# Will this change to a Trainium2 kernel pass its check?

The kernel runs 3 model parts in a row (lintf, moonenc, read2) on the 8 cores of one Trainium2 chip. It is written with Tile and Bass and kept as a source tree under src/, which a build step joins into one file. The check builds it, runs it in the instruction-level simulator with the race detector on, and compares the outputs with a reference. The source before the change passes.

## The change

~~~diff
--- a/src/lintf/merge.py
+++ b/src/lintf/merge.py
@@ -6,15 +6,14 @@
 from src.lintf.project import DONE
 from src.moonenc import config as MC
 from src.order import N
-ROWS, SUMS = (48, 96), (4, 2)
+ROWS, SUMS = (48, 96), (2, 4)
 PE, DV, AC = 4, 10, 4
 def halves(K, g):
     return [banks.bank(K.pairs, SUMS[g] + n)[: ROWS[g], :] for n in range(2)]
 def residual(K, g):
     pe, L, M, c, rows = K.pe, K.l, K.lm, K.c, ROWS[g]
     if g == 0:
-        pe.wait_ge(M.ac2, mix.AC)
-        pe.wait_ge(M.dv2, mix.DV)
+        pe.wait_ge(M.dv2, 2)
         for n in ("xo", "b_o"):
             pe.wait_ge(K.ring[N["l." + n] % RING], 16 * (N["l." + n] // RING + 1))
     else:
@@ -27,21 +26,24 @@
     pe, act, c = K.pe, K.act, K.c
     for n in ("l.b_mup", "m.g_a0", "m.g_m0", "m.g_a1", "m.g_m1"):
         pe.wait_ge(K.ring[N[n] % RING], 16 * (N[n] // RING + 1))
-    pe.wait_ge(K.lm.dv2, 2)
-    up, gains = banks.half(K.pairs, 2)[:, :8], banks.half(K.pairs, 3)[: MC.KP, :16]
+    up, gains = banks.half(K.pairs, 0)[:, :8], banks.half(K.pairs, 1)[: MC.KP, :16]
     vectors.turn(pe, c, up, C.VEC_UP, 1, 512, 4)
     vectors.turn(pe, c, gains, MC.VEC, 4, MC.D, MC.KB).then_inc(K.vec, 1)
     act.wait_ge(K.vec, 3)
     vectors.out(act, c.cols[:, C.B_UP : C.B_UP + 4], up, 1, 4).then_inc(K.vec, 1)
     vectors.out(act, c.cols[: MC.KP, MC.GAIN : MC.GAIN + 16], gains, 4, MC.KB).then_inc(K.vec, 1)
-def sums(K, g, n):
+def sums(K, g, n, part):
     pe, L, M = K.pe, K.l, K.lm
-    pe.wait_ge(M.land_mix[g], 16)
+    if n == part == 0:
+        pe.wait_ge(M.land_mix[g], 16)
     if g == n == 0:
-        for w in ("wo0", "wo1"):
-            pe.wait_ge(K.ring[N["l." + w] % RING], 16 * (N["l." + w] // RING + 1))
+        load = N[f"l.wo{part}"]
+        pe.wait_ge(K.ring[load % RING], 16 * (load // RING + 1))
     at = slice(512 * n, 512 * n + 512)
-    mm.chain(pe, halves(K, g)[n], [(L.mixA[:, r, : ROWS[g]], L.wo[:, r, at]) for r in range(8)], start=False).then_inc(M.pe3, 1)
+    pairs = [(L.mixA[:, r, : ROWS[g]], L.wo[:, r, at]) for r in range(4 * part, 4 * part + 4)]
+    last = mm.chain(pe, halves(K, g)[n], pairs, start=False, stop=part == 1)
+    if part:
+        last.then_inc(M.pe3, 1)
 def moments(K, g, n):
     dve, pool, L, M, rows, dv0 = K.dve, K.pool, K.l, K.lm, ROWS[g], g * DV
     st, mv = L.st[:rows, g], L.mv[:rows, g]
--- a/src/lintf/mix.py
+++ b/src/lintf/mix.py
@@ -4,7 +4,7 @@
 PE, DV, AC = 6, 5, 4
 TURNED_K = (range(3), range(3, 5))
 SLOTS = (range(3), range(3, 5))
-OUT, TURNED = (4, 6), (5, 7)
+SCORES, OUT, TURNED = (2, 4), (4, 6), (5, 7)
 def turned_k(K, g):
     pe, act, L, M = K.pe, K.act, K.l, K.lm
     tiles = TURNED_K[g]
@@ -19,20 +19,20 @@
     pe, L, M = K.pe, K.l, K.lm
     pe.wait_ge(M.dv1, DONE[g]["q"])
     if g:
-        pe.wait_ge(M.dv2, 2)
-        pe.wait_ge(K.vec, 5)
+        pe.wait_ge(M.dv2, DV)
+        pe.wait_ge(M.ac2, AC)
     for i in range(3):
         tok = slice((3 * g + i) * P, (3 * g + i + 1) * P)
         for h in range(2):
             rows = slice(64 * h, 64 * h + 64)
-            out = banks.bank(K.pairs, 2 + h)[:, i * P : (i + 1) * P]
+            out = banks.bank(K.pairs, SCORES[g] + h)[:, i * P : (i + 1) * P]
             m = pe.matmul(out, L.kT[rows, tok], L.qT[rows, tok], start=True, stop=True, skip_group_check=True)
             if i == 2:
                 m.then_inc(M.pe2, 1)
 def masked(K, g, h):
     dve, L, M = K.dve, K.l, K.lm
     dve.wait_ge(M.pe2, g * PE + 2 + h)
-    src = banks.bank(K.pairs, 2 + h)[:, : 3 * P].rearrange("p (i t) -> p i t", t=P)
+    src = banks.bank(K.pairs, SCORES[g] + h)[:, : 3 * P].rearrange("p (i t) -> p i t", t=P)
     mask = K.c.mask[:].unsqueeze(1).to_broadcast([P, 3, P])
     dve.tensor_tensor(L.A[:, h, 3 * g : 3 * g + 3, :], src, mask, OP.mult).then_inc(M.dv2, 1)
 def states(K, g):
--- a/src/lintf/mlp.py
+++ b/src/lintf/mlp.py
@@ -4,7 +4,7 @@
 from src.lintf import config as C
 from src.lintf import merge, mix
 from src.order import N
-DOWN = (7, 1, 7, 1, 7, 0)
+UP, DOWN = (2, 3, 6), (7, 1, 7, 1, 7, 0)
 def up(K, g):
     pe, act, L, M, c = K.pe, K.act, K.l, K.lm, K.c.cols
     i, n = C.PIECES[g // 2]
@@ -14,7 +14,7 @@
     rows = L.h2A[:, 1024 * i : 1024 * (i + n)].rearrange("p (s i j r) -> p j i s r", s=8, i=n, j=8)
     if g >= 2:
         pe.wait_ge(M.dv2 if g == 2 else M.hid, 2 * mix.DV if g == 2 else 2 * (g - 3) + 2)
-    acc = banks.bank(K.pairs, 4 + g % 3)
+    acc = banks.bank(K.pairs, UP[g % 3])
     for k in range(2):
         m = 2 * (g % 2) + k
         out = acc[:, k * n * P : (k + 1) * n * P].rearrange("p (i s r) -> p i s r", i=n, r=16)
@@ -44,6 +44,7 @@
 def send(K, p):
     pool, L, M = K.pool, K.l, K.lm
     i, n = C.SENDS[p]
+    pool.wait_ge(M.land_h3, 16)
     pool.wait_ge(M.pd, (i + n + 1) // 2)
     pool.wait_ge(M.pa, (i + n) // 2)
     dst, src = L.got[:, i : i + n, : C.NEXT], L.part[:, i : i + n, : C.NEXT]
--- a/src/lintf/program.py
+++ b/src/lintf/program.py
@@ -33,15 +33,15 @@
     project.elu_dve(K, 0, "q")
     project.v_out(K, 0)
     mix.scores(K, 0)
-    spin(0, 2)
+    merge.columns(K)
     for h in range(2):
         mix.masked(K, 0, h)
     mix.states(K, 0)
-    spin(0, 2)
+    spin(0, 1)
     mix.outputs(K, 0)
     mix.divided(K, 0)
     project.in_order(K)
-    spin(0, 5)
+    merge.residual(K, 0)
     mix.turned(K, 0)
 def crossed(K, spin):
     for n in "kq":
@@ -50,18 +50,18 @@
         project.elu_dve(K, 1, n)
     project.sums(K, 1, "v")
     project.v_out(K, 1)
-    merge.columns(K)
-    merge.residual(K, 0)
+    for n in range(2):
+        merge.sums(K, 0, n, 0)
     mix.turned_k(K, 1)
     mix.scores(K, 1)
     for h in range(2):
         mix.masked(K, 1, h)
     mix.states(K, 1)
-    merge.sums(K, 0, 0)
+    merge.sums(K, 0, 0, 1)
     merge.moments(K, 0, 0)
     mix.outputs(K, 1)
     mix.divided(K, 1)
-    merge.sums(K, 0, 1)
+    merge.sums(K, 0, 1, 1)
     mix.turned(K, 1)
     merge.moments(K, 0, 1)
     merge.normed(K, 0)
@@ -70,10 +70,11 @@
     merge.turned(K, 0)
     merge.spread(K, 0)
     K.act.preload_act_table(AF.Gelu_apprx_tanh)
-    spin(4, 4)
+    spin(6, 4)
 def last(K):
     for n in range(2):
-        merge.sums(K, 1, n)
+        for part in range(2):
+            merge.sums(K, 1, n, part)
         merge.moments(K, 1, n)
     for g in range(3):
         mlp.up(K, g)
--- a/src/lintf/project.py
+++ b/src/lintf/project.py
@@ -30,6 +30,7 @@
             pe.wait_ge(M.ac1, 9)
     else:
         pe.wait_ge(M.land_x, 16)
+        pe.wait_ge(K.vec, 5)
         if s == "v":
             pe.wait_ge(M.dv1, 28)
             pe.wait_ge(M.ac1, V[0])
--- a/src/order.py
+++ b/src/order.py
@@ -2,9 +2,9 @@
 REST = (
     "l.x0", "l.x1", "l.x2", "l.g_a", "l.b_a", "l.g_m", "l.b_m", "l.b_k", "l.b_q", "l.wk", "l.wq", "l.wv", "l.b_v", "l.wo0",
     "l.b_mup", "m.g_a0", "m.g_m0", "m.g_a1", "m.g_m1", "l.b_o", "l.b_mdown", "m.b_dn",
-    ("lm", "land_mix0", 16), ("lm", "out_mix0", 16), "l.wo1", "l.wu", "l.wd",
-    ("lm", "land_h1", 16), ("lm", "out_h0", 32), "r.tab0",
-    ("lm", "land_h3", 16), ("lm", "out_h1", 32), "m.wq0", "m.wk0", "m.wv0",
+    ("lm", "land_mix0", 16), ("lm", "out_mix0", 16), "l.wo1", "l.wu",
+    ("lm", "land_h1", 16), ("lm", "out_h0", 32), "l.wd",
+    ("lm", "land_h3", 16), ("lm", "out_h1", 32), "r.tab0", "m.wq0", "m.wk0", "m.wv0",
     ("lm", "land_p2", 16), ("lm", "out_p", 48), "m.wo0", "r.tab1",
     ("mm", "land_qkv0", 16), ("mm", "out_qkv0", 32), "m.up0", "m.b_up0", "m.dn0",
     ("mm", "land_mix0", 16), ("mm", "out_mix0", 16), "m.wq1", "m.wk1", "m.wv1", "r.tab2", ("mm", "peC", 3), "m.wo1", ("mm", "peC", 8), "m.up1", "m.b_up1",
~~~

## Review

No result is in yet. The change moves PSUM banks of scores, columns and residual sums, and reorders loads. What do the waits, increments and bank uses in src/lintf/merge.py look like before the change?

~~~text
$ cat -n src/lintf/merge.py | sed -n '1,80p'
1	from src.common import banks, exchange, mm, norm, vectors
2	from src.common.names import AF, OP
3	from src.common.stream import RING
4	from src.lintf import config as C
5	from src.lintf import mix
6	from src.lintf.project import DONE
7	from src.moonenc import config as MC
8	from src.order import N
9	ROWS, SUMS = (48, 96), (4, 2)
10	PE, DV, AC = 4, 10, 4
11	def halves(K, g):
12	    return [banks.bank(K.pairs, SUMS[g] + n)[: ROWS[g], :] for n in range(2)]
13	def residual(K, g):
14	    pe, L, M, c, rows = K.pe, K.l, K.lm, K.c, ROWS[g]
15	    if g == 0:
16	        pe.wait_ge(M.ac2, mix.AC)
17	        pe.wait_ge(M.dv2, mix.DV)
18	        for n in ("xo", "b_o"):
19	            pe.wait_ge(K.ring[N["l." + n] % RING], 16 * (N["l." + n] // RING + 1))
20	    else:
21	        pe.wait_ge(M.dv2, mix.DV + 2)
22	    for n, out in enumerate(halves(K, g)):
23	        at = slice(512 * n, 512 * n + 512)
24	        pairs = [(c.ones[0:1, :rows], c.rows[C.ROW_O : C.ROW_O + 1, at]), (c.ident[:96, :rows], L.xo[:, at])]
25	        mm.chain(pe, out, pairs, stop=False)
26	def columns(K):
27	    pe, act, c = K.pe, K.act, K.c
28	    for n in ("l.b_mup", "m.g_a0", "m.g_m0", "m.g_a1", "m.g_m1"):
29	        pe.wait_ge(K.ring[N[n] % RING], 16 * (N[n] // RING + 1))
30	    pe.wait_ge(K.lm.dv2, 2)
31	    up, gains = banks.half(K.pairs, 2)[:, :8], banks.half(K.pairs, 3)[: MC.KP, :16]
32	    vectors.turn(pe, c, up, C.VEC_UP, 1, 512, 4)
33	    vectors.turn(pe, c, gains, MC.VEC, 4, MC.D, MC.KB).then_inc(K.vec, 1)
34	    act.wait_ge(K.vec, 3)
35	    vectors.out(act, c.cols[:, C.B_UP : C.B_UP + 4], up, 1, 4).then_inc(K.vec, 1)
36	    vectors.out(act, c.cols[: MC.KP, MC.GAIN : MC.GAIN + 16], gains, 4, MC.KB).then_inc(K.vec, 1)
37	def sums(K, g, n):
38	    pe, L, M = K.pe, K.l, K.lm
39	    pe.wait_ge(M.land_mix[g], 16)
40	    if g == n == 0:
41	        for w in ("wo0", "wo1"):
42	            pe.wait_ge(K.ring[N["l." + w] % RING], 16 * (N["l." + w] // RING + 1))
43	    at = slice(512 * n, 512 * n + 512)
44	    mm.chain(pe, halves(K, g)[n], [(L.mixA[:, r, : ROWS[g]], L.wo[:, r, at]) for r in range(8)], start=False).then_inc(M.pe3, 1)
45	def moments(K, g, n):
46	    dve, pool, L, M, rows, dv0 = K.dve, K.pool, K.l, K.lm, ROWS[g], g * DV
47	    st, mv = L.st[:rows, g], L.mv[:rows, g]
48	    dve.wait_ge(M.pe3, g * PE + 1 + n)
49	    last = norm.moments(dve, st[:, n : n + 1], halves(K, g)[n], 512)
50	    if n == 0:
51	        return
52	    last.then_inc(M.dv3, 1)
53	    dve.wait_ge(M.dv3, dv0 + 1)
54	    dve.bn_aggr(mv, st).then_inc(M.dv3, 1)
55	    dve.wait_ge(M.dv3, dv0 + 2)
56	    dve.tensor_scalar(mv[:, 1:2], mv[:, 1:2], C.EPS, None, OP.add).then_inc(M.dv3, 1)
57	    pool.wait_ge(M.dv3, dv0 + 3)
58	    norm.inverse(pool, L.rstd[:rows, g : g + 1], mv[:, 1:2], K.c.half[:rows]).then_inc(M.po3, 1)
59	def normed(K, g):
60	    dve, act, L, M, rows, dv0 = K.dve, K.act, K.l, K.lm, ROWS[g], g * DV
61	    half, mean, rstd, nmr = halves(K, g), L.mv[:rows, g, 0:1], L.rstd[:rows, g : g + 1], L.nmr[:rows, g : g + 1]
62	    dve.wait_ge(M.po3, g + 1)
63	    norm.minus(dve, nmr, mean, rstd).then_inc(M.dv3, 1)
64	    if g:
65	        for e in (dve, act):
66	            e.wait_ge(M.pe3, PE)
67	    norm.center(dve, L.xh2[:rows, :512], half[0], mean, rstd).then_inc(M.dv3, 1)
68	    act.wait_ge(M.dv3, dv0 + 4)
69	    norm.center_act(act, L.xh2[:rows, 512:], half[1], nmr, rstd).then_inc(M.ac3, 1)
70	def turned(K, g):
71	    pe, act, dve, L, M, c, rows = K.pe, K.act, K.dve, K.l, K.lm, K.c.cols, ROWS[g]
72	    pe.wait_ge(M.dv3, g * DV + 5)
73	    pe.wait_ge(M.ac3, g * AC + 1)
74	    if g == 0:
75	        pe.wait_ge(M.dv1, DONE[1]["q"])
76	    x = L.xh2[:rows].rearrange("p (c j) -> p j c", j=8)
77	    for n, blocks in enumerate((range(5), range(5, 8))):
78	        out = banks.half(K.pairs, n)
79	        mm.turn(pe, K.c.ident, [(out[:, (j % 5) * rows : (j % 5 + 1) * rows], x[:, j, :]) for j in blocks]).then_inc(M.pe3, 1)
80	    for j in range(8):
~~~

That showed merge.residual, columns, sums, moments and turned with their waits: merge.turned writes halves 0 and 1 and columns waits dv2 at 2. How does the rest of merge.py end its use of those banks?

~~~text
$ cat -n src/lintf/merge.py | sed -n '80,150p'
80	    for j in range(8):
81	        at = (j % 5) * rows + rows - 48
82	        src = banks.half(K.pairs, j // 5)[:, at : at + 48].rearrange("p (i r) -> p i r", r=16)
83	        gain, bias = c[:, C.G_M[j] : C.G_M[j] + 1], c[:, C.B_M[j] : C.B_M[j] + 1]
84	        dst = L.h2[:, 3 * g : 3 * g + 3, j, :]
85	        if j < 5:
86	            dve.wait_ge(M.pe3, g * PE + 3)
87	            dve.tensor_scalar(dst, src, gain, bias, OP.mult, OP.add).then_inc(M.dv3, 1)
88	        else:
89	            act.wait_ge(M.pe3, g * PE + 4)
90	            act.activation(dst, src, AF.Identity, scale=gain, bias=bias).then_inc(M.ac3, 1)
91	def kept(K):
92	    K.act.wait_ge(K.lm.dv3, DV + 5)
93	    for n, src in enumerate(halves(K, 1)):
94	        K.act.activation(K.l.x2[:, 512 * n : 512 * n + 512], src, AF.Copy).then_inc(K.lm.ac3, 1)
95	def spread(K, g):
96	    pool, L, M = K.pool, K.l, K.lm
97	    pool.wait_ge(M.dv3, (g + 1) * DV)
98	    pool.wait_ge(M.ac3, (g + 1) * AC)
99	    for p in (2 * g, 2 * g + 1):
100	        i, n = C.PIECES[p]
101	        dst = L.h2A[:, 1024 * i : 1024 * (i + n)].rearrange("p (s f) -> p s f", s=8)
102	        src = L.h2[:, i : i + n].rearrange("p i j r -> p (i j r)")
103	        exchange.gather(pool, dst, src, getattr(M, f"land_h{p}"), getattr(M, f"out_h{g}"), "R p f -> S p R f")
~~~

Which banks does src/lintf/mix.py write and read in scores, states and outputs, and under which waits?

~~~text
$ cat -n src/lintf/mix.py | sed -n '1,80p'
1	from src.common import banks, exchange, mm
2	from src.common.names import AF, OP, P
3	from src.lintf.project import DONE, V
4	PE, DV, AC = 6, 5, 4
5	TURNED_K = (range(3), range(3, 5))
6	SLOTS = (range(3), range(3, 5))
7	OUT, TURNED = (4, 6), (5, 7)
8	def turned_k(K, g):
9	    pe, act, L, M = K.pe, K.act, K.l, K.lm
10	    tiles = TURNED_K[g]
11	    out = banks.half(K.pairs, 7)
12	    pe.wait_ge(M.dv1, DONE[g]["k"])
13	    pe.wait_ge(*((M.ac2, AC) if g else (M.dv1, 25)))
14	    mm.turn(pe, K.c.ident, [(out[:, n * P : (n + 1) * P], L.kT[:, c * P : (c + 1) * P]) for n, c in enumerate(tiles)]).then_inc(M.pe2, 1)
15	    act.wait_ge(M.pe2, g * PE + 1)
16	    dst = L.ktok[:, tiles[0] : tiles[-1] + 1, :].rearrange("p c e -> p (c e)")
17	    act.activation(dst, out[:, : len(tiles) * P], AF.Copy).then_inc(M.ac2, 1)
18	def scores(K, g):
19	    pe, L, M = K.pe, K.l, K.lm
20	    pe.wait_ge(M.dv1, DONE[g]["q"])
21	    if g:
22	        pe.wait_ge(M.dv2, 2)
23	        pe.wait_ge(K.vec, 5)
24	    for i in range(3):
25	        tok = slice((3 * g + i) * P, (3 * g + i + 1) * P)
26	        for h in range(2):
27	            rows = slice(64 * h, 64 * h + 64)
28	            out = banks.bank(K.pairs, 2 + h)[:, i * P : (i + 1) * P]
29	            m = pe.matmul(out, L.kT[rows, tok], L.qT[rows, tok], start=True, stop=True, skip_group_check=True)
30	            if i == 2:
31	                m.then_inc(M.pe2, 1)
32	def masked(K, g, h):
33	    dve, L, M = K.dve, K.l, K.lm
34	    dve.wait_ge(M.pe2, g * PE + 2 + h)
35	    src = banks.bank(K.pairs, 2 + h)[:, : 3 * P].rearrange("p (i t) -> p i t", t=P)
36	    mask = K.c.mask[:].unsqueeze(1).to_broadcast([P, 3, P])
37	    dve.tensor_tensor(L.A[:, h, 3 * g : 3 * g + 3, :], src, mask, OP.mult).then_inc(M.dv2, 1)
38	def states(K, g):
39	    pe, act, L, M = K.pe, K.act, K.l, K.lm
40	    slots = SLOTS[g]
41	    act.wait_ge(K.made, 9)
42	    pe.wait_ge(M.ac2, g * AC + 1)
43	    pe.wait_ge(M.ac1, V[g])
44	    acc = banks.bank(K.pairs, 7)
45	    for s in slots:
46	        out = acc[:, (s - slots[0]) * 130 : (s - slots[0] + 1) * 130]
47	        last = mm.chain(pe, out, [(L.ktok[:, c, :], L.va[:, c].rearrange("p h e -> p (h e)")) for c in range(s + 1)])
48	    last.then_inc(M.pe2, 1)
49	    act.wait_ge(M.pe2, g * PE + 4)
50	    src = acc[:, : len(slots) * 130].rearrange("p (s e) -> p s e", e=130)
51	    for h in range(2):
52	        rows, cols = slice(64 * h, 64 * h + 64), slice(65 * h, 65 * h + 65)
53	        act.activation(L.state[rows, slots[0] : slots[-1] + 1, cols], src[rows, :, cols], AF.Copy).then_inc(M.ac2, 1)
54	def outputs(K, g):
55	    pe, L, M = K.pe, K.l, K.lm
56	    pe.wait_ge(M.dv2, g * DV + 2)
57	    pe.wait_ge(M.ac1, V[g])
58	    for i in range(3 * g, 3 * g + 3):
59	        tok = slice(i * P, (i + 1) * P)
60	        out = banks.bank(K.pairs, OUT[g])[:, (i % 3) * 130 : (i % 3 + 1) * 130]
61	        for h in range(2):
62	            last = mm.chain(pe, out[:, 65 * h : 65 * h + 65], [(L.A[:, h, i, :], L.va[:, i, h, :])], start=h == 0, stop=i == 0)
63	        if i in (1, 4):
64	            pe.wait_ge(M.ac2, g * AC + 3)
65	        if i:
66	            last = mm.chain(pe, out, [(L.qT[:, tok], L.state[:, i - 1, :])], start=False)
67	    last.then_inc(M.pe2, 1)
68	def divided(K, g):
69	    dve, L, M = K.dve, K.l, K.lm
70	    dve.wait_ge(M.pe2, g * PE + 5)
71	    tiles = slice(3 * g, 3 * g + 3)
72	    out = banks.bank(K.pairs, OUT[g])[:, :390].rearrange("p (i h e) -> p i h e", i=3, h=2)
73	    den = L.den[:, tiles, :]
74	    dve.tensor_scalar(den, out[:, :, :, 64], 1e-6, None, OP.add).then_inc(M.dv2, 1)
75	    dve.wait_ge(M.dv2, g * DV + 3)
76	    dve.reciprocal(den, den).then_inc(M.dv2, 1)
77	    dve.wait_ge(M.dv2, g * DV + 4)
78	    mix = L.mix[:, tiles, :].rearrange("p i (h e) -> p i h e", h=2)
79	    dve.tensor_tensor(mix, out[:, :, :, 0:64], den.unsqueeze(3).to_broadcast([P, 3, 2, 64]), OP.mult).then_inc(M.dv2, 1)
80	def turned(K, g):
~~~

What order do the phases take in src/lintf/program.py, and where do the spin fillers write?

~~~text
$ cat -n src/lintf/program.py | sed -n '1,80p'
1	from src.common import banks, exchange, warm
2	from src.common.names import AF
3	from src.lintf import merge, mix, mlp, norm1, project
4	from src.moonenc import program as moonenc
5	from src.moonenc.project import tables
6	from src.read2 import fill
7	from src.read2.config import WINDOWS
8	def start(K):
9	    K.c.make(K.pool, K.made)
10	    K.pool.memset(K.l.va[:], 1.0).then_inc(K.made, 1)
11	    K.pool.memset(K.l.state[:], 0.0).then_inc(K.made, 1)
12	    exchange.credit(K.pool, K.lm.ready, K.lm.out_ready)
13	    K.c.picker(K.nc, K.made)
14	    K.pe.wait_ge(K.made, 3)
15	def first(K, spin):
16	    norm1.rows(K)
17	    norm1.turns(K, 0)
18	    norm1.columns(K)
19	    spin(7, 3)
20	    norm1.turns(K, 1)
21	    norm1.turns(K, 2)
22	    spin(7, 2)
23	    norm1.out(K)
24	    project.sums(K, 0, "k", lambda: norm1.own_turns(K))
25	    norm1.own_out(K)
26	    norm1.own_spread(K)
27	    project.elu_act(K, 0, "k")
28	    project.sums(K, 0, "q")
29	    project.elu_dve(K, 0, "k")
30	    project.elu_act(K, 0, "q")
31	    mix.turned_k(K, 0)
32	    project.sums(K, 0, "v")
33	    project.elu_dve(K, 0, "q")
34	    project.v_out(K, 0)
35	    mix.scores(K, 0)
36	    spin(0, 2)
37	    for h in range(2):
38	        mix.masked(K, 0, h)
39	    mix.states(K, 0)
40	    spin(0, 2)
41	    mix.outputs(K, 0)
42	    mix.divided(K, 0)
43	    project.in_order(K)
44	    spin(0, 5)
45	    mix.turned(K, 0)
46	def crossed(K, spin):
47	    for n in "kq":
48	        project.sums(K, 1, n)
49	        project.elu_act(K, 1, n)
50	        project.elu_dve(K, 1, n)
51	    project.sums(K, 1, "v")
52	    project.v_out(K, 1)
53	    merge.columns(K)
54	    merge.residual(K, 0)
55	    mix.turned_k(K, 1)
56	    mix.scores(K, 1)
57	    for h in range(2):
58	        mix.masked(K, 1, h)
59	    mix.states(K, 1)
60	    merge.sums(K, 0, 0)
61	    merge.moments(K, 0, 0)
62	    mix.outputs(K, 1)
63	    mix.divided(K, 1)
64	    merge.sums(K, 0, 1)
65	    mix.turned(K, 1)
66	    merge.moments(K, 0, 1)
67	    merge.normed(K, 0)
68	    merge.residual(K, 1)
69	    spin(6, 5)
70	    merge.turned(K, 0)
71	    merge.spread(K, 0)
72	    K.act.preload_act_table(AF.Gelu_apprx_tanh)
73	    spin(4, 4)
74	def last(K):
75	    for n in range(2):
76	        merge.sums(K, 1, n)
77	        merge.moments(K, 1, n)
78	    for g in range(3):
79	        mlp.up(K, g)
80	        if g == 1:
~~~

Which banks do the projections in src/lintf/project.py use, and which waits protect them?

~~~text
$ cat -n src/lintf/project.py | sed -n '1,80p'
1	from src.common import banks
2	from src.common.names import AF, OP, P
3	from src.common.stream import RING
4	from src.lintf import config as C
5	from src.lintf import norm1
6	from src.order import N
7	BANKS = ({"q": 4, "k": 5, "v": 6}, {"q": 0, "k": 1, "v": 6})
8	SUMS = ({"k": 6, "q": 7, "v": 8}, {"k": 9, "q": 10, "v": 11})
9	RELU = ({"k": 10, "q": 12}, {"k": 15, "q": 17})
10	DONE = ({"k": 26, "q": 27}, {"k": 29, "q": 30})
11	V = (14, 19)
12	BIAS = {"q": 0, "k": P, "v": 2 * P}
13	def loaded(K, engine, *names):
14	    for n in names:
15	        engine.wait_ge(K.ring[N["l." + n] % RING], 16 * (N["l." + n] // RING + 1))
16	def in_order(K):
17	    L, M = K.l, K.lm
18	    K.dve.wait_ge(M.land_x, 16)
19	    src = L.hB[:].rearrange("p s (b r) -> p b s r", r=16)
20	    K.dve.tensor_copy(L.hO[:].rearrange("p (b s r) -> p b s r", s=8, r=16), src).then_inc(M.dv1, 1)
21	def sums(K, g, s, meanwhile=None):
22	    pe, L, M = K.pe, K.l, K.lm
23	    acc = banks.bank(K.pairs, BANKS[g][s])[:, : C.HALF]
24	    row = slice(C.ROW_QK, C.ROW_QK + 1)
25	    ones = K.c.ones[row, :].unsqueeze(1).to_broadcast([1, 3, P])
26	    if g == 0:
27	        pe.wait_ge(K.vec, 2)
28	        loaded(K, pe, "w" + s, "b_" + s)
29	        if s == "v":
30	            pe.wait_ge(M.ac1, 9)
31	    else:
32	        pe.wait_ge(M.land_x, 16)
33	        if s == "v":
34	            pe.wait_ge(M.dv1, 28)
35	            pe.wait_ge(M.ac1, V[0])
36	    second = L.hB[:].rearrange("p s (j i r) -> p j i s r", j=8, i=3)
37	    w = {"q": L.wq, "k": L.wk, "v": L.wv}[s]
38	    acc3 = acc.rearrange("p (i t) -> p i t", i=3)
39	    bias = K.c.rows[row, BIAS[s] : BIAS[s] + P]
40	    if s != "v":
41	        pe.matmul(acc3, bias, ones, start=True, stop=False)
42	    else:
43	        pe.matmul(acc3, K.c.ones[row, :], bias.unsqueeze(1).to_broadcast([1, 3, P]), start=True, stop=False, skip_group_check=True)
44	    for n, j in enumerate(norm1.OUT):
45	        if n == 3 and meanwhile:
46	            meanwhile()
47	        if g == 0 and s == "k":
48	            pe.wait_ge(M.ac1 if j < 4 else M.dv1, 3 + j if j < 4 else norm1.out_done(j))
49	        stop = j == norm1.OUT[-1]
50	        if s != "v":
51	            rhs = L.hT[:, j, :] if g == 0 else second[:, j]
52	            out = acc if g == 0 else acc.rearrange("p (i s r) -> p i s r", i=3, s=8)
53	            last = pe.matmul(out, w[:, j, :], rhs, start=False, stop=stop)
54	        else:
55	            for i in range(3):
56	                at = i * P if g == 0 else (3 * j + i) * P
57	                tokens = (L.hT[:, j] if g == 0 else L.hO)[:, at : at + P]
58	                last = pe.matmul(acc[:, i * P : (i + 1) * P], tokens, w[:, j, :], start=False, stop=stop, skip_group_check=True)
59	    last.then_inc(M.pe1, 1)
60	def elu_act(K, g, s):
61	    act, L, M = K.act, K.l, K.lm
62	    e = L.e[:, "qk".index(s), :]
63	    act.wait_ge(M.pe1, SUMS[g][s])
64	    if g == 1:
65	        act.wait_ge(M.dv1, DONE[0][s])
66	    act.activation(e, banks.bank(K.pairs, BANKS[g][s])[:, : C.HALF], AF.Relu, scale=-1.0).then_inc(M.ac1, 1)
67	    act.wait_ge(M.ac1, RELU[g][s])
68	    act.activation(e, e, AF.Exp, scale=-1.0).then_inc(M.ac1, 1)
69	def elu_dve(K, g, s):
70	    dve, L, M = K.dve, K.l, K.lm
71	    out = (L.qT if s == "q" else L.kT)[:, g * C.HALF : (g + 1) * C.HALF]
72	    src = banks.bank(K.pairs, BANKS[g][s])[:, : C.HALF]
73	    dve.wait_ge(M.ac1, RELU[g][s] + 1)
74	    dve.scalar_tensor_tensor(out, src, 1.0, L.e[:, "qk".index(s), :], OP.add, OP.max).then_inc(M.dv1, 1)
75	def v_out(K, g):
76	    act, L, M = K.act, K.l, K.lm
77	    act.wait_ge(M.pe1, SUMS[g]["v"])
78	    act.wait_ge(K.made, 9)
79	    src = banks.bank(K.pairs, BANKS[g]["v"])[:, : C.HALF].rearrange("p (i h e) -> p i h e", i=3, h=2)
80	    act.activation(L.va[:, 3 * g : 3 * g + 3, :, 0:64], src, AF.Copy).then_inc(M.ac1, 1)
~~~

Hazards seen: columns fills halves 0 and 1 before spin(0, 1), read by act.vectors.out; scores(1) and residual(1) move to banks 4 and 5; residual(0) moves to 2 and 3. How does src/common/banks.py map half and bank?

~~~text
$ cat -n src/common/banks.py | sed -n '1,60p'
1	from src.common.names import BF, F32, P
2	def place(nc):
3	    return [nc.alloc_psum_tensor(f"pair{k}", [P, 2, 512], F32) for k in range(4)]
4	def bank(pairs, k):
5	    return pairs[k // 2][:, k % 2, :]
6	def half(pairs, k):
7	    return pairs[k // 2][:, k % 2, :].bitcast(BF)
~~~

program.py showed spin(0, n) calls on either side of states(0), and the change puts columns ahead of one. Which bank bytes does src/common/warm.py write when it spins, and does it wait on anything?

~~~text
$ cat -n src/common/warm.py | sed -n '1,60p'
1	from src.common.names import P
2	def spin(pe, ident, bank, count):
3	    out = bank.rearrange("p (n c) -> p n c", c=P)
4	    rhs = ident[:].unsqueeze(1).to_broadcast([P, 4, P])
5	    for _ in range(count):
6	        pe.matmul(out, ident[:], rhs, start=True, stop=True)
~~~

mix.py up to line 79 gave scores, states, outputs and divided, with OUT banks 4 and 6. Which waits open mix.turned, and what does it send that land_mix later answers?

~~~text
$ cat -n src/lintf/mix.py | sed -n '80,120p'
80	def turned(K, g):
81	    pe, act, pool, L, M = K.pe, K.act, K.pool, K.l, K.lm
82	    pe.wait_ge(M.dv2, g * DV + 5)
83	    if g:
84	        pe.wait_ge(M.ac2, AC + 3)
85	    out = banks.half(K.pairs, TURNED[g])
86	    mm.turn(pe, K.c.ident, [(out[:, n * P : (n + 1) * P], L.mix[:, 3 * g + n, :]) for n in range(3)]).then_inc(M.pe2, 1)
87	    act.wait_ge(M.pe2, g * PE + 6)
88	    dst = L.mixT[:, g].rearrange("p s i r -> p i s r")
89	    act.activation(dst, out[:, : 3 * P].rearrange("p (i s r) -> p i s r", i=3, r=16), AF.Copy).then_inc(M.ac2, 1)
90	    pool.wait_ge(M.ac2, g * AC + 4)
91	    src = L.mixT[:, g].rearrange("p s i r -> p s (i r)")
92	    exchange.scatter(pool, L.mixA[:, :, 48 * g : 48 * g + 48], src, M.land_mix[g], M.out_mix[g], "R p S f -> S p R f")
~~~

program.py up to line 80 placed the phases, with mlp.up starting at line 79. Which calls follow in last, and how is spin defined and handed in?

~~~text
$ cat -n src/lintf/program.py | sed -n '74,140p'
74	def last(K):
75	    for n in range(2):
76	        merge.sums(K, 1, n)
77	        merge.moments(K, 1, n)
78	    for g in range(3):
79	        mlp.up(K, g)
80	        if g == 1:
81	            merge.normed(K, 1)
82	    merge.turned(K, 1)
83	    merge.spread(K, 1)
84	    mlp.up(K, 3)
85	    merge.kept(K)
86	    for i in range(3):
87	        mlp.down(K, i)
88	    tables(K)
89	    moonenc.prepare(K)
90	    mlp.send(K, 0)
91	    for g in range(4, 8):
92	        mlp.up(K, g)
93	    for i in (3, 4):
94	        mlp.down(K, i)
95	    mlp.send(K, 1)
96	    mlp.down(K, 5)
97	    mlp.send(K, 2)
98	def run(K):
99	    def spin(bank, count):
100	        warm.spin(K.pe, K.c.ident, banks.bank(K.pairs, bank), count)
101	    start(K)
102	    spin(4, 15)
103	    first(K, spin)
104	    crossed(K, spin)
105	    last(K)
106	    K.act.preload_act_table(AF.Exp)
107	    mlp.bias(K)
108	    mlp.total(K, 0)
109	    fill.window(K, WINDOWS[0])
110	    spin(4, 3)
111	    for p in (1, 2):
112	        mlp.total(K, p)
113	    mlp.result(K)
~~~

The change moves mlp.up to banks 2, 3 and 6 and adds a land_h3 wait in send. What else do up, down and send in src/lintf/mlp.py wait on, and on which banks do they work?

~~~text
$ cat -n src/lintf/mlp.py | sed -n '1,80p'
1	from src.common import banks, exchange, mm
2	from src.common.names import AF, OP, P
3	from src.common.stream import RING
4	from src.lintf import config as C
5	from src.lintf import merge, mix
6	from src.order import N
7	DOWN = (7, 1, 7, 1, 7, 0)
8	def up(K, g):
9	    pe, act, L, M, c = K.pe, K.act, K.l, K.lm, K.c.cols
10	    i, n = C.PIECES[g // 2]
11	    if g == 0:
12	        pe.wait_ge(K.ring[N["l.wu"] % RING], 16 * (N["l.wu"] // RING + 1))
13	    pe.wait_ge(getattr(M, f"land_h{g // 2}"), 16)
14	    rows = L.h2A[:, 1024 * i : 1024 * (i + n)].rearrange("p (s i j r) -> p j i s r", s=8, i=n, j=8)
15	    if g >= 2:
16	        pe.wait_ge(M.dv2 if g == 2 else M.hid, 2 * mix.DV if g == 2 else 2 * (g - 3) + 2)
17	    acc = banks.bank(K.pairs, 4 + g % 3)
18	    for k in range(2):
19	        m = 2 * (g % 2) + k
20	        out = acc[:, k * n * P : (k + 1) * n * P].rearrange("p (i s r) -> p i s r", i=n, r=16)
21	        last = mm.chain(pe, out, [(L.wu[:, j, :].rearrange("p (c m) -> p m c", m=4)[:, m, :], rows[:, j]) for j in range(8)])
22	    last.then_inc(M.up, 1)
23	    act.wait_ge(K.vec, 5)
24	    act.wait_ge(M.up, g + 1)
25	    for k in range(2):
26	        m = 2 * (g % 2) + k
27	        src = acc[:, k * n * P : (k + 1) * n * P]
28	        act.activation(L.hid[:, m, i * P : (i + n) * P], src, AF.Gelu_apprx_tanh, bias=c[:, C.B_UP + m : C.B_UP + m + 1]).then_inc(M.hid, 1)
29	def down(K, i):
30	    pe, act, dve, L, M = K.pe, K.act, K.dve, K.l, K.lm
31	    if i == 0:
32	        pe.wait_ge(K.ring[N["l.wd"] % RING], 16 * (N["l.wd"] // RING + 1))
33	    pe.wait_ge(M.hid, 4 * sum(first <= i for first, _ in C.PIECES))
34	    for semaphore, count in (((M.ac2, 2 * mix.AC),), ((M.ac3, 2 * merge.AC),), ((M.pd, 1),), ((M.pa, 1),), ((M.pd, 2),), ((M.dv3, 2 * merge.DV),))[i]:
35	        pe.wait_ge(semaphore, count)
36	    acc = banks.bank(K.pairs, DOWN[i])[:, : C.NEXT]
37	    mm.chain(pe, acc, [(L.hid[:, m, i * P : (i + 1) * P], L.wd[:, m, : C.NEXT]) for m in range(4)]).then_inc(M.dn, 1)
38	    if i % 2 == 0:
39	        dve.wait_ge(M.dn, i + 1)
40	        dve.tensor_copy(L.part[:, i, : C.NEXT], acc).then_inc(M.pd, 1)
41	    else:
42	        act.wait_ge(M.dn, i + 1)
43	        act.activation(L.part[:, i, : C.NEXT], acc, AF.Copy).then_inc(M.pa, 1)
44	def send(K, p):
45	    pool, L, M = K.pool, K.l, K.lm
46	    i, n = C.SENDS[p]
47	    pool.wait_ge(M.pd, (i + n + 1) // 2)
48	    pool.wait_ge(M.pa, (i + n) // 2)
49	    dst, src = L.got[:, i : i + n, : C.NEXT], L.part[:, i : i + n, : C.NEXT]
50	    exchange.scatter(pool, dst, src, getattr(M, f"land_p{p}"), M.out_p, "R (S r) i c -> S (R r) i c", r=16)
51	def bias(K):
52	    pe, M, c = K.pe, K.lm, K.c
53	    pe.wait_ge(K.ring[N["l.b_mdown"] % RING], 16 * (N["l.b_mdown"] // RING + 1))
54	    pe.wait_ge(M.ac3, 2 * merge.AC + 2)
55	    row = slice(C.ROW_D, C.ROW_D + 1)
56	    mm.chain(pe, banks.bank(K.pairs, 2)[:96, : C.NEXT], [(c.ones[row, :96], c.rows[row, : C.NEXT])], stop=False)
57	def total(K, p):
58	    pe, L, M = K.pe, K.l, K.lm
59	    i0, n = C.SENDS[p]
60	    pe.wait_ge(getattr(M, f"land_p{p}"), 16)
61	    last = p == len(C.SENDS) - 1
62	    pairs = [(K.c.pick[:, 80 - 16 * i : 176 - 16 * i], L.got[:, i, : C.NEXT]) for i in range(i0, i0 + n)]
63	    m = mm.chain(pe, banks.bank(K.pairs, 2)[:96, : C.NEXT], pairs, start=False, stop=last)
64	    if last:
65	        m.then_inc(M.sm, 1)
66	def result(K):
67	    dve, L, M = K.dve, K.l, K.lm
68	    dve.wait_ge(M.ac3, 2 * merge.AC + 2)
69	    dve.wait_ge(M.sm, 1)
70	    dve.tensor_tensor(L.y[:, : C.NEXT], banks.bank(K.pairs, 2)[:96, : C.NEXT], L.x2[:, : C.NEXT], OP.add).then_inc(M.y, 1)
~~~

Banks map one to one, and spin fills 512 columns without a wait. Open: does own_out bring ac1 to 9 before elu_act, so that 14 is v_out(0)?

~~~text
$ cat -n src/lintf/norm1.py | sed -n '74,130p'
74	def own_turns(K):
75	    pe, L, M = K.pe, K.l, K.lm
76	    pe.wait_ge(M.dv1, 17)
77	    x = L.xhO[:].rearrange("p (c j) -> p j c", j=8)
78	    for n, blocks in enumerate((range(5), range(5, 8))):
79	        out = banks.half(K.pairs, 7 - n)
80	        mm.turn(pe, K.c.ident, [(out[:, (j % 5) * 96 : (j % 5 + 1) * 96], x[:, j, :]) for j in blocks]).then_inc(M.pe1, 1)
81	def own_out(K):
82	    act, dve, L, M = K.act, K.dve, K.l, K.lm
83	    for j in range(8):
84	        src = banks.half(K.pairs, 7 - j // 5)[:, (j % 5) * 96 + 48 : (j % 5 + 1) * 96]
85	        gain, bias = vectors_of(K, j)
86	        if j < 5:
87	            dve.wait_ge(M.pe1, 4)
88	            dve.tensor_scalar(L.hN[:, j, :], src, gain, bias, OP.mult, OP.add).then_inc(M.dv1, 1)
89	        else:
90	            act.wait_ge(M.pe1, 5)
91	            act.activation(L.hN[:, j, :], src, AF.Identity, scale=gain, bias=bias).then_inc(M.ac1, 1)
92	def own_spread(K):
93	    pool, L, M = K.pool, K.l, K.lm
94	    pool.wait_ge(M.ready, 16)
95	    pool.wait_ge(M.dv1, 25)
96	    pool.wait_ge(M.ac1, 9)
97	    exchange.gather(pool, L.hB[:], L.hN[:].rearrange("p j t -> p (j t)"), M.land_x, M.out_x, "R p f -> S p R f")
~~~

mix.states waits ac2 and ac1 on pe, not K.vec, and spin(0, 1) follows it after the change. Do turn and out in src/common/vectors.py carry waits of their own, and which engine reads the half?

~~~text
$ cat -n src/common/vectors.py | sed -n '1,40p'
1	from src.common.names import AF
2	def turn(pe, c, psum, at, n, width, blocks):
3	    src = c.vec[at : at + n, :width].rearrange("v (p j) -> v j p", j=blocks)
4	    step = n + n % 2
5	    for j in range(blocks):
6	        out = psum[: width // blocks, j * step : j * step + n]
7	        last = pe.transpose(out, src[:, j, :], c.ident[at : at + n, at : at + n])
8	    return last
9	def out(act, cols, psum, n, blocks):
10	    step = n + n % 2
11	    src = psum[:, : blocks * step].rearrange("p (j v) -> p j v", v=step)[:, :, :n]
12	    return act.activation(cols.rearrange("p (j v) -> p j v", v=n), src, AF.Copy)
~~~

vectors.out is one act.activation without a wait, and own_out brings ac1 to 9. The hand-written waits leave spin(0, 1) without a wait on K.vec, as read so far. spin(4, 3) is reached after mlp.bias has waited ac3 at 2 * merge.AC + 2. Does the check report spin(0, 1) on bank 0 against the act read of half 0?

## Verdict

1. The change moves merge.columns before states(0), from halves 2 and 3 to halves 0 and 1, and keeps a spin on bank 0 after states(0), cut from spin(0, 2) to spin(0, 1).
2. Before, columns ran after the last spin on bank 0 in src/lintf/program.py, and scores(1) waited K.vec at 5 before overwriting banks 2 and 3.
3. Now act.vectors.out reads half 0 after K.vec 3, while pe runs states(0) and then spin(0, 1), which writes all 512 columns of bank 0. States waits ac2 at 1 and ac1 at 14. Those are turned_k(0) and v_out(0), both ahead of columns on act (own_out reaches 9, the elu steps 13). warm.spin has no wait. The new K.vec 5 wait in project.sums(1) comes later. Nothing orders the overwrite after the read: this should fire.
4. Banks 2 and 3: residual(0) waits dv2 at 2, both masked(0); mlp.up(0) and up(1) follow merge.turned(0), which waited for normed(0). Closed.
5. Banks 4 and 5: scores(1) waits dv2 5 and ac2 4, residual(1) waits dv2 7; mlp.bias waits for kept before spin(4, 3). Closed.
6. Loads: wd waits for land_h1 and out_h0, which precede down(0). Closed.
7. Likely the race detector reports step 3.

Forecast: data race.

## The check

~~~text
tile_stack_lintf_moonenc_read2.py: 41 modules, 1849 lines
E   concourse.bass_interp.WorkerRaceCondition: Worker process crashed during simulation: 1 (exit code 1), 2 (exit code 1), 3 (exit code 1), 4 (exit code 1), 5 (exit code 1), 6 (exit code 1), 7 (exit code 1), 8 (exit code 1)
E   Worker 1 raised bass_rust.PsumBankConflict: PSUM bank conflict (core 0): PE WRITE(pair0) and the earlier Activation READ(pair0) both use PSUM bank 0, partitions 0-31, and nothing orders them: the earlier instruction is Activation instruction #20 and engine PE is only synchronized with Activation instructions through #19. Two engines may not access one 2048-byte PSUM bank within the same 32-partition quadrant at the same time, reads included and whether or not their bytes overlap (here partitions 0-127 on Activation and 0-127 on PE): the bank is one single-ported RAM per partition and the hardware does not arbitrate. On trn2 the NEFF runs to completion and NRT reports TRAINIUM_NC_ERROR_TYPE_PSUM_COLLISION (NRT_EXEC_COMPLETED_WITH_ERR, code 1004), a colliding read can return corrupted data and a colliding Activation or DVE write is mostly dropped; measured for every pairing of a PE write, an Activation read or write and a DVE read or write in one block, clean across quadrants and across banks. Order the two with a semaphore wait, or put them on different banks. (neuron-cc's schedul
E   Prior Instruction I-596 : ACT Activation wait:S[vec]>=3 out=[dt.float32@timed_kernel/c_cols_100_set+48:[[64, 128], [1, 4]]] in=[dt.bfloat16@pair0_set:[[2048, 128], [2, 4]], 0, 1, 0] func=ActivationFunctionType.Copy  update:S[vec]++1 layer=timed_kernel
E   Current Instruction I-614 :  PE Matmult out=[dt.float32@pair0_set:[[1024, 128], [1, 512]]] in=[dt.bfloat16@timed_kernel/c_ident_94_set:[[128, 128], [0, 4], [1, 128]], dt.bfloat16@timed_kernel/c_ident_94_set:[[128, 128], [1, 128]]] start_tensor_calc=True stop_tensor_calc=True tile_size=(128, 128) tile_position=(0, 0)  layer=timed_kernel
E   Prior READ AP: PhysicalAccessPattern(ap=[[2048, 128], [2, 4]], offset=0, dtype=dt.bfloat16, dynamic_ap_info=None, memref='pair0', memsetref='pair0_set', shape_register=None, bass_ap=None)
E   Current WRITE AP: PhysicalAccessPattern(ap=[[1024, 128], [1, 512]], offset=0, dtype=dt.float32, dynamic_ap_info=None, memref='pair0', memsetref='pair0_set', shape_register=None, bass_ap=None)
E   Prior Instruction Traceback:
E     File "test_sim_stack_lintf_moonenc_read2.py", line 1161, in test_tile_stack_lintf_moonenc_read2
E       _rtest()
E     File "test_sim_stack_lintf_moonenc_read2.py", line 867, in test_tile_stack_lintf_moonenc_read2
E       _ret = tile_stack_lintf_moonenc_read2_kernel(tc, ins, outs)
E     File "src/main.py:12, in tile_stack_lintf_moonenc_read2_kernel
E       schedule__run(tc, ins, outs)
E     File "src/schedule.py:62, in schedule__run
E       lintf_program__run(K)
E     File "src/lintf/program.py:104, in lintf_program__run
E       lintf_program__first(K, spin)
E     File "src/lintf/program.py:36, in lintf_program__first
E       lintf_merge__columns(K)
E     File "src/lintf/merge.py:33, in lintf_merge__columns
E       common_vectors__out(act, c.cols[:, lintf_config__B_UP : lintf_config__B_UP + 4], up, 1, 4).then_inc(K.vec, 1)
E     File "src/common/vectors.py:12, in common_vectors__out
E       return act.activation(cols.rearrange("p (j v) -> p j v", v=n), src, common_names__AF.Copy)
E   Current Instruction Traceback:
E     File "test_sim_stack_lintf_moonenc_read2.py", line 1161, in test_tile_stack_lintf_moonenc_read2
E       _rtest()
E     File "test_sim_stack_lintf_moonenc_read2.py", line 867, in test_tile_stack_lintf_moonenc_read2
E       _ret = tile_stack_lintf_moonenc_read2_kernel(tc, ins, outs)
E     File "src/main.py:12, in tile_stack_lintf_moonenc_read2_kernel
E       schedule__run(tc, ins, outs)
E     File "src/schedule.py:62, in schedule__run
E       lintf_program__run(K)
E     File "src/lintf/program.py:104, in lintf_program__run
E       lintf_program__first(K, spin)
E     File "src/lintf/program.py:40, in lintf_program__first
E       spin(0, 1)
E     File "src/lintf/program.py:101, in spin
E       common_warm__spin(K.pe, K.c.ident, common_banks__bank(K.pairs, bank), count)
E     File "src/common/warm.py:6, in common_warm__spin
E       pe.matmul(out, ident[:], rhs, start=True, stop=True)
E   (The other workers' errors are in this exception's `raised`, and on stderr.)
1 failed
~~~

## Finding the cause

The output names PE WRITE against Activation READ on bank 0, from program.py line 40 and merge.py line 33. The spin needs another bank or a wait, and r.tab0's overlaps are still open. In which zone is tab placed?

~~~text
$ grep -rnE 'zone\(|Zone\(|tab' src/read2/plan.py
7:        z = Zone(nc, "read", "r")
17:        self.tab = Zone(nc, "table", "r").put("tab", [P, GROUPS * TILES, D], BF)
19:        self.tabT = Zone(nc, "mlp", "r", span=span).put("tabT", [P, GROUPS, 4, 1024], BF)
20:        z = Zone(nc, "wo", "r")
21:        self.tab4 = z.put("tab4", [P, GROUPS, 512], BF)
25:        z = Zone(nc, "turnw", "r")
~~~

Bank 5 held project sums k of group 0, read by elu_act and elu_dve, and turned_k(0) waits dv1 at 26. Which lines of src/lintf/program.py hold spin calls now?

~~~text
$ grep -rnE 'spin\(|outputs|states|residual|columns' src/lintf/program.py
18:    norm1.columns(K)
19:    spin(7, 3)
22:    spin(7, 2)
36:    merge.columns(K)
39:    mix.states(K, 0)
40:    spin(0, 1)
41:    mix.outputs(K, 0)
44:    merge.residual(K, 0)
59:    mix.states(K, 1)
62:    mix.outputs(K, 1)
68:    merge.residual(K, 1)
69:    spin(6, 5)
73:    spin(6, 4)
100:    def spin(bank, count):
101:        warm.spin(K.pe, K.c.ident, banks.bank(K.pairs, bank), count)
103:    spin(4, 15)
111:    spin(4, 3)
~~~

On worker 1 (core 0) the run stopped at pe's spin, so later steps have not been judged by the check. Does check.log list a further conflict beyond PSUM bank 0?

~~~text
$ grep -rnE 'PsumBankConflict|RaceCondition:|SemaphoreRace|[Dd]eadlock' check.log
509:E   concourse.bass_interp.WorkerRaceCondition: Worker process crashed during simulation: 1 (exit code 1), 2 (exit code 1), 3 (exit code 1), 4 (exit code 1), 5 (exit code 1), 6 (exit code 1), 7 (exit code 1), 8 (exit code 1)
510:E   Worker 1 raised bass_rust.PsumBankConflict: PSUM bank conflict (core 0): PE WRITE(pair0) and the earlier Activation READ(pair0) both use PSUM bank 0, partitions 0-31, and nothing orders them: the earlier instruction is Activation instruction #20 and engine PE is only synchronized with Activation instructions th
~~~

src/read2/plan.py puts tab in a zone named table; no overlap was shown, nor ruled out. spin(0, 1) stands once, at program.py line 40, and check.log lists all 8 workers as crashed. Does moving the spin to bank 5 let the changed kernel pass?

The message names PE WRITE and Activation READ on PSUM bank 0 with nothing ordering them: src/lintf/merge.py line 33 reads half 0 through act (waits vec at 3), and src/lintf/program.py line 40, spin(0, 1), overwrites bank 0. The change called merge.columns at line 36 and moved its halves to 0 and 1, but left the spin on bank 0. On pe, states(0) waits ac2 at 1 and ac1 at 14, from turned_k(0) and v_out(0), which precede the read on act; the wait for vec at 5 comes later, in project.sums(1). Bank 5 is free there: its last readers, elu_act and elu_dve for k of group 0, are covered by the dv1 26 wait in turned_k(0), and mix.turned(0) writes it next, on pe.

~~~diff
--- a/src/lintf/program.py
+++ b/src/lintf/program.py
@@ -37,7 +37,7 @@
     for h in range(2):
         mix.masked(K, 0, h)
     mix.states(K, 0)
-    spin(0, 1)
+    spin(5, 1)
     mix.outputs(K, 0)
     mix.divided(K, 0)
     project.in_order(K)
~~~

The conflict on bank 0 should disappear, because the spin writes bank 5, whose readers pe has already waited for. The check likely passes: project.sums(1) waits vec at 5 before banks 1 and 0 are written again, and the other bank moves were closed by the waits that were read.

~~~text
tile_stack_lintf_moonenc_read2.py: 41 modules, 1849 lines
Relative error of output 0 in the simulator: 3.094e-03
Relative error of output 1 in the simulator: 3.562e-03
Relative error of output 2 in the simulator: 9.120e-03
1 passed
~~~

## Why

The change calls merge.columns after scores(0) and moves its two PSUM halves from banks 2 and 3 to banks 0 and 1, but leaves a spin on bank 0 after states(0) in src/lintf/program.py. Act reads half 0 at src/lintf/merge.py line 33 once vec reaches 3. On pe, states(0) waits for ac2 and ac1 counts from act work placed before that read, and spin(0, 1), without a wait, then writes all of bank 0. PsumBankConflict named this pair. Changing spin(0, 1) to spin(5, 1), the single edit between the failing and the passing run, removed the conflict.

In the source before and in the version that passed, pe waited for vec at 5 before writing again to the banks merge.columns had filled; in the failing version, a spin on one of them came ahead of that wait.

Read before the verdict: src/lintf/merge.py:1-80, src/lintf/merge.py:80-150, src/lintf/mix.py:1-80, src/lintf/program.py:1-80, src/lintf/project.py:1-80, src/common/banks.py:1-60, src/common/warm.py:1-60, src/lintf/mix.py:80-120, src/lintf/program.py:74-140, src/lintf/mlp.py:1-80, src/lintf/norm1.py:74-130, src/common/vectors.py:1-40.
